# Will this change to a Trainium2 kernel pass its check?

The kernel runs 3 model parts in a row (unet, mamba780, pythia1b) on the 8 cores of one Trainium2 chip. It is written with Tile and Bass and kept as a source tree under src/, which a build step joins into one file. The check builds it, runs it in the instruction-level simulator with the race detector on, and compares the outputs with a reference. The source before the change passes.

## The change

~~~diff
--- a/src/common/exchange.py
+++ b/src/common/exchange.py
@@ -8,7 +8,8 @@
         counts = [cc.remote_dma_broadcast_einops(dst, src, remote_sem=sem, repeat=pattern, sizes=sizes) for sem, (dst, src, pattern, sizes) in zip(cc.sems, parts)]
         for sem, n, part in zip(cc.sems, counts, parts):
             assert n == ARRIVALS
-            cc.wait_inc(sem, n, acquire=[part[0]])
+            for _ in range(8):
+                cc.wait_inc(sem, 2, acquire=[part[0]], block_collective=True)
 def scatter(tc, dst, src, pattern, stream=None):
     with tc.collective(replica_groups=GROUPS, shared_outs=[dst], sems=1, stream=stream) as cc:
         n = cc.remote_dma_broadcast_einops(dst, src, remote_sem=cc.sems[0], rearrange=pattern)
~~~

## Review

The change replaces one wait for n arrivals by eight waits for 2 with block_collective=True in src/common/exchange.py. What is ARRIVALS there, and what does the whole file around the changed loop look like?

~~~text
$ cat -n src/common/exchange.py | sed -n '1,60p'
1	from concourse import mybir
2	from concourse.replica_groups import get_cc_xor_peer_info
3	CORES = 8
4	GROUPS = [list(range(8))]
5	ARRIVALS = 16
6	def gather(tc, *parts, stream=None):
7	    with tc.collective(replica_groups=GROUPS, shared_outs=[p[0] for p in parts], sems=len(parts), stream=stream) as cc:
8	        counts = [cc.remote_dma_broadcast_einops(dst, src, remote_sem=sem, repeat=pattern, sizes=sizes) for sem, (dst, src, pattern, sizes) in zip(cc.sems, parts)]
9	        for sem, n, part in zip(cc.sems, counts, parts):
10	            assert n == ARRIVALS
11	            cc.wait_inc(sem, n, acquire=[part[0]])
12	def scatter(tc, dst, src, pattern, stream=None):
13	    with tc.collective(replica_groups=GROUPS, shared_outs=[dst], sems=1, stream=stream) as cc:
14	        n = cc.remote_dma_broadcast_einops(dst, src, remote_sem=cc.sems[0], rearrange=pattern)
15	        cc.wait_inc(cc.sems[0], n, acquire=[dst])
16	def collect(tc, *parts):
17	    with tc.collective(replica_groups=GROUPS, shared_outs=[p[0] for p in parts], sems=len(parts), alternate_barrier_sems=True) as cc:
18	        cc.wait_entry_barrier(synchronizes=[])
19	        for arm in tc.SwitchCoreId([mybir.EngineType.Pool], n=128):
20	            rank = arm.logical % CORES
21	            for sem, (buffer, source, place) in zip(cc.sems, parts):
22	                if rank:
23	                    to = get_cc_xor_peer_info(arm.logical, rank)
24	                    cc.remote_dma(place(rank), source, remote_sem=sem, pid=to.peer_pid, routing_id=to.peer_routing_id, dma_engine_mask=to.peer_dma_mask)
25	                else:
26	                    arrivals = sum(get_cc_xor_peer_info(arm.logical, r).peer_dma_mask.bit_count() for r in range(1, CORES))
27	                    cc.wait_inc(sem, arrivals, acquire=[buffer])
~~~

ARRIVALS is 16 and the old gather waited once per part for all 16; the new loop makes eight waits of 2, the same total. Where is wait_inc defined, and where does block_collective appear in the library?

~~~text
$ grep -rnE 'block_collective|def wait_inc' lib/concourse
(library or docs, not printed)
~~~

The grep pointed to lib/concourse/tile.py, wait_inc at line 727, with the flag used at 802 and 806, and a docstring on it from 746. What does a blocking wait execute, how does it consume the semaphore count, and may several follow one another?

~~~text
$ cat -n lib/concourse/tile.py | sed -n '727,806p'
(library or docs, not printed)
~~~

The docstring at 737-782 says a blocking wait executes on Pool and holds the later sends of its collective; repeated waits add up, likely, but the lines do not state it. Hazards to weigh: intermediate counts that different senders can meet (semaphore race), a Pool queue blocked before something a peer needs (deadlock), readers ordered behind an early wait (data race). Where does lib state rules for partial counts?

~~~text
$ grep -rnE '(semaphore|Semaphore) race|[Pp]artial (count|arriv|wait)|several (wait_inc|markers)|different increments|any subset|ambiguous.*(sem|incr|wait)|remote_wait_inc\(' lib/concourse
(library or docs, not printed)
~~~

The rules for partial counts are still open. Which places in src use gather, scatter, collect or wait_inc, and which of them pass a stream?

~~~text
$ grep -rnE 'gather\(|scatter\(|collect\(|wait_inc|tc\.collective|stream=|block_collective' src
src/mamba/layer.py:15:    gather(k.tc, (a["ma.pays"][:, :, :].bitcast(words), a["ma.pay"][:, :].bitcast(words), "R p n -> S p R n", None))
src/mamba/layer.py:20:    scatter(k.tc, a["ma.parts"][:, :, :], a["ma.part"][:, :, :, :].rearrange("p s i c -> p (s i c)"), "R p (S x) -> S p R x", stream=ROWS)
src/schedule.py:84:    collect(tc, pythia.last(k), *mamba.last(k))
src/common/exchange.py:6:def gather(tc, *parts, stream=None):
src/common/exchange.py:7:    with tc.collective(replica_groups=GROUPS, shared_outs=[p[0] for p in parts], sems=len(parts), stream=stream) as cc:
src/common/exchange.py:11:            cc.wait_inc(sem, n, acquire=[part[0]])
src/common/exchange.py:12:def scatter(tc, dst, src, pattern, stream=None):
src/common/exchange.py:13:    with tc.collective(replica_groups=GROUPS, shared_outs=[dst], sems=1, stream=stream) as cc:
src/common/exchange.py:15:        cc.wait_inc(cc.sems[0], n, acquire=[dst])
src/common/exchange.py:16:def collect(tc, *parts):
src/common/exchange.py:17:    with tc.collective(replica_groups=GROUPS, shared_outs=[p[0] for p in parts], sems=len(parts), alternate_barrier_sems=True) as cc:
src/common/exchange.py:27:                    cc.wait_inc(sem, arrivals, acquire=[buffer])
src/unet/layer.py:6:    gather(k.tc, *((a[f"un.H{m}{h}{j}"][:, :, :], a[f"un.hs{n}{h}{j}"][:, :], CHANNELS, {"p": 16}) for h in "ab" for j in "01"))
src/unet/layer.py:25:    gather(tc, pair("a"), pair("b"), (third, a["un.mixs3"][:, :], slots, None), pair("c"))
src/unet/layer.py:29:    gather(k.tc, *((a[f"y0.{i}"][:, 0:1280], a[f"un.y0s{i}"][:, :], "R p c -> S p (R c)", None) for i in range(4)))
~~~

src calls gather at src/mamba/layer.py line 15 and src/unet/layer.py lines 6, 25 and 29, with no stream there; the scatter at layer.py line 20 uses stream=ROWS. The lib search pointed to bass_core_rust.pyi line 350. Does the contract of remote_wait_inc there say how successive waits on one slot are counted and ordered?

~~~text
$ cat -n lib/concourse/bass_core_rust.pyi | sed -n '348,425p'
(library or docs, not printed)
~~~

The stub holds signatures alone and no counting rule. The docs may carry it. Which pages in docs speak of a race on a semaphore, of a wait met by different increments, or of counts announced by remote waits?

~~~text
$ grep -rnE '[Ss]emaphore race|remote_wait_inc|wait_inc|increments (can|could|may)|intermediate|race detector|cumulative' docs
(library or docs, not printed)
~~~

docs 05-dma-engines.md line 152 says that while the semaphore of a DMA is short of its full 16, the count does not show which of its bytes are there, and 02-tile.md 328-329 gives placement rules for wait_inc; neither settles the detector's verdict. Does lib name a detector error for a semaphore wait that unordered increments can satisfy?

~~~text
$ grep -rnE 'Semaphore[A-Z][A-Za-z]*(Race|Error|Conflict|Hazard)|[Rr]ace.*[Ss]emaphore|[Ss]emaphore.*[Rr]ac(e|y)|increments? .*(unordered|ambiguous|not ordered|either order|which)' lib/concourse
(library or docs, not printed)
~~~

The search pointed to lib/concourse/race_detector.py, whose line 1 opens a docstring, with SemaphoreRace at line 11, and race_detector.pyi line 42, where SemaphoreRace subclasses RaceCondition. What does the stub say about when a wait at a count below the total is reported?

~~~text
$ cat -n lib/concourse/race_detector.pyi | sed -n '1,80p'
(library or docs, not printed)
~~~

The detector's rule on low counts is still open. Does any library kernel or comment describe a wait below the full number of arrivals, or how the detector treats one?

~~~text
$ grep -rnE 'race detector (rejects|refuses|reports|cannot|sees|flags|takes|needs|accepts)|detector.*(wait|count)|(wait|count).*detector' lib/concourse
(library or docs, not printed)
~~~

Lines 1-80 of race_detector.pyi declare SemaphoreRace without a condition, and the search showed no rule for a wait below the full number. The docstring of race_detector.py is unread. Does it state the condition for a wait that several unordered increments can meet?

~~~text
$ cat -n lib/concourse/race_detector.py | sed -n '1,60p'
(library or docs, not printed)
~~~

For the deadlock hazard: in src/unet/layer.py, which sends and collectives stand around the gathers at lines 6, 25 and 29, and does any branch let one core's Pool order differ?

~~~text
$ cat -n src/unet/layer.py | sed -n '1,60p'
1	from src.common.exchange import gather
2	from src.unet import attend, conv, norm, out
3	CHANNELS = "R (p a) c -> S (R p) a c"
4	def spread(k, n, m):
5	    a = k.arena
6	    gather(k.tc, *((a[f"un.H{m}{h}{j}"][:, :, :], a[f"un.hs{n}{h}{j}"][:, :], CHANNELS, {"p": 16}) for h in "ab" for j in "01"))
7	def both(k, m):
8	    return [[k.arena[f"un.H{m}{h}{j}"] for j in "01"] for h in "ab"]
9	def enter(k):
10	    norm.first(k, k.arena["un.x"], 0)
11	    spread(k, 0, 0)
12	def conv1(k):
13	    a = k.arena
14	    conv.run(k, "un.conv1", both(k, 0), a["un.w1"], a["un.cbb1"], None, a["un.y"], 2, 1, True)
15	    spread(k, 1, 1)
16	def conv2(k):
17	    a = k.arena
18	    conv.run(k, "un.conv2", both(k, 1), a["un.w2"], a["un.cbb2"], a["un.x"], a["un.x1"], 3, 0, False)
19	    spread(k, 0, 0)
20	def attention(k):
21	    a, tc = k.arena, k.tc
22	    attend.run(k, both(k, 0))
23	    third, slots = a["un.mixall3"][:, :, :].rearrange("p g (h n) -> p (g h) n", h=2), "R p n -> S p R n"
24	    pair = lambda t: (a[f"un.mixall{t}"][:, :, :], a[f"un.mixs{t}"][:, :], slots, None)
25	    gather(tc, pair("a"), pair("b"), (third, a["un.mixs3"][:, :], slots, None), pair("c"))
26	def finish(k):
27	    a = k.arena
28	    out.run(k)
29	    gather(k.tc, *((a[f"y0.{i}"][:, 0:1280], a[f"un.y0s{i}"][:, :], "R p c -> S p (R c)", None) for i in range(4)))
30	def store(k, outs):
31	    for i in range(4):
32	        k.nc.sync.dma_start(out=outs[0][128 * i : 128 * i + 128, :], in_=k.arena[f"y0.{i}"][:, 0:1280])
~~~

src/unet/layer.py shows four parts per gather at lines 6, 25 and 29 and no branch by core. race_detector.py re-exports Rust types and states no such condition, so neither file shows the detector's rule for low counts; that hazard stays open. Does the check report a semaphore race at the waits in gather of src/common/exchange.py?

## Verdict

1. The change alters gather in src/common/exchange.py: one marker for n = ARRIVALS = 16 (lines 5, 10, 11) becomes eight waits of 2 with block_collective=True. The sum is 8 x 2 = 16, so the total announced is unchanged.
2. Before, tile.py lines 745-746 say the marker executes nothing; later accesses of part[0] wait for the arrivals. Now each wait executes on Pool (746-749). The thresholds are likely 2, 4, up to 16.
3. Deadlock: line 8 sends every part before the waits, and among the deadlocks that the docstring names are those of a blocking wait (771-773): a later send of its collective belongs to the set it counts, or a peer cannot make the counted sends until such a send has reached it. src/unet/layer.py has no branch by core. The placement of the scatter at src/mamba/layer.py line 20 was not read, so this is likely closed, not proven.
4. Data race: each wait acquires the same buffer, and a reader likely follows the last one, at 16. No line read proves it.
5. Semaphore race: the peers send on one semaphore with nothing in gather that orders them against each other. A wait at 2 can therefore likely be met by different increments; 05-dma-engines.md line 152 says of a DMA's own count that a value short of the full 16 does not show which of its bytes are there. Only the full 16 is unambiguous. The detector's rule is in Rust and was not seen, so this is open.
6. The semaphore race weighs most and likely fires: the detector rejects the first executed wait below 16.

Forecast: semaphore race.

## The check

~~~text
tile_stack_unet_mamba780_pythia1b.py: 45 modules, 1816 lines
E   concourse.bass_interp.WorkerRaceCondition: Worker process crashed during simulation: 1 (exit code 1), 2 (exit code 1), 7 (exit code 1), 8 (exit code 1)
E   Worker 1 raised bass_rust.SemaphoreRace: Pool (I-450) waits for semaphore $139 collective_0_88 >= 2, which can be met by core 6 (I-428) (incremented it to 2) and also by core 0 (I-428) (incremented it to 4): on hardware the wait may pass after either.
E   (The other workers' errors are in this exception's `raised`, and on stderr.)
1 failed
~~~

## Finding the cause

The check reported a SemaphoreRace: Pool I-450 waits for collective_0_88 >= 2, met by core 6 or by core 0, each adding 2. Which source lines does check.log give for the wait and the increments, and do other workers report the same count?

~~~text
$ grep -rnE 'SemaphoreRace|exchange\.py|I-450|I-428|src/.*layer\.py|deadlock' check.log
31:bass_rust.SemaphoreRace: core 7 (I-428) increments semaphore 139:collective_0_88 from 2 to 4 and is ordered neither after Pool (I-450)'s wait for it >= 2 nor after core 6 (I-428) (incremented it to 2), which that wait counted: on hardware it may land first and be what that wait saw instead.
47:bass_rust.SemaphoreRace: core 6 (I-428) increments semaphore 139:collective_0_88 from 2 to 4 and is ordered neither after Pool (I-450)'s wait for it >= 2 nor after core 7 (I-428) (incremented it to 2), which that wait counted: on hardware it may land first and be what that wait saw instead.
61:bass_rust.SemaphoreRace: Pool (I-450) waits for semaphore $139 collective_0_88 >= 2, which can be met by core 6 (I-428) (incremented it to 2) and also by core 0 (I-428) (incremented it to 4): on hardware the wait may pass after either.
75:bass_rust.SemaphoreRace: Pool (I-450) waits for semaphore $139 collective_0_88 >= 2, which can be met by core 6 (I-428) (incremented it to 2) and also by core 1 (I-428) (incremented it to 8): on hardware the wait may pass after either.
90:E   Worker 1 raised bass_rust.SemaphoreRace: Pool (I-450) waits for semaphore $139 collective_0_88 >= 2, which can be met by core 6 (I-428) (incremented it to 2) and also by core 0 (I-428) (incremented it to 4): on hardware the wait may pass after either.
~~~

check.log lines 31, 47, 61 and 75 name the same wait, Pool I-450 on collective_0_88 >= 2, and the same sends, I-428 of cores 0, 1, 6 and 7; they give no source line. Does one executed wait for the full count, with block_collective=True kept, pass the check?

The loop added to gather in src/common/exchange.py executes waits below the full count. Pool I-450 waits for collective_0_88 >= 2. Each peer's broadcast (I-428) adds 2 to that semaphore, and nothing orders the peers' broadcasts among themselves: check.log line 61 has core 6 bring it to 2 and core 0 to 4, line 75 has core 1 bring it to 8. Either core's increment can therefore be the one that meets the wait. Only the sum, 8 waits of 2 = 16 = ARRIVALS (line 5), needs every increment. The inner loop with wait_inc(sem, 2, ...) makes the low thresholds; block_collective=True makes them execute on Pool (tile.py 746-749). The earlier marker for n did not execute.

~~~diff
--- a/src/common/exchange.py
+++ b/src/common/exchange.py
@@ -8,8 +8,7 @@
         counts = [cc.remote_dma_broadcast_einops(dst, src, remote_sem=sem, repeat=pattern, sizes=sizes) for sem, (dst, src, pattern, sizes) in zip(cc.sems, parts)]
         for sem, n, part in zip(cc.sems, counts, parts):
             assert n == ARRIVALS
-            for _ in range(8):
-                cc.wait_inc(sem, 2, acquire=[part[0]], block_collective=True)
+            cc.wait_inc(sem, n, acquire=[part[0]], block_collective=True)
 def scatter(tc, dst, src, pattern, stream=None):
     with tc.collective(replica_groups=GROUPS, shared_outs=[dst], sems=1, stream=stream) as cc:
         n = cc.remote_dma_broadcast_einops(dst, src, remote_sem=cc.sems[0], rearrange=pattern)
~~~

The check likely passes: the wait executed on each slot is for 16, which needs every arrival, so no other set of increments can meet it. The risk left is a deadlock from Pool being held, likely small because line 8 issues all the sends of a gather before its first wait.

~~~text
tile_stack_unet_mamba780_pythia1b.py: 45 modules, 1815 lines
Relative error of output 0 in the simulator: 3.511e-03
Relative error of output 1 in the simulator: 5.477e-03
Relative error of output 2 in the simulator: 5.939e-03
1 passed
~~~

## Why

In src/common/exchange.py the changed gather made eight waits of 2 on each semaphore, with block_collective=True, in place of one announcement of n, asserted equal to ARRIVALS = 16. The check raised SemaphoreRace: Pool (I-450) waits for collective_0_88 >= 2, which core 6 (I-428) could meet and also core 0 (I-428); check.log line 31 says core 7's increment was ordered after neither the wait nor core 6's. The patch put one wait for n on each semaphore, kept block_collective=True, and passed, so blocking alone did not cause the failure; no run tried eight waits of 2 without that flag. To carry away: in gather, announcing all 16 arrivals at once on each semaphore held, with and without block_collective=True, while blocking waits of 2 failed at >= 2, which different cores' increments could meet.

Read before the verdict: src/common/exchange.py:1-60, lib/concourse/tile.py:727-806, lib/concourse/bass_core_rust.pyi:348-425, lib/concourse/race_detector.pyi:1-80, lib/concourse/race_detector.py:1-60, src/unet/layer.py:1-60.
